# Will this change to a Trainium2 kernel pass its check?

The kernel runs 3 model parts in a row (eva02, sana, gemma270) on the 8 cores of one Trainium2 chip. It is written with Tile and Bass and kept as a source tree under src/, which a build step joins into one file. The check builds it, runs it in the instruction-level simulator with the race detector on, and compares the outputs with a reference. The source before the change passes.

## The change

~~~diff
--- a/src/common/stream.py
+++ b/src/common/stream.py
@@ -1,4 +1,5 @@
 from src.common.arena import BF16, SLOTS, SLOT
+DEPTH = 4
 class Load:
     def __init__(self, shape, parts):
         self.shape, self.parts = shape, parts
@@ -8,7 +9,7 @@
         self.filled = [tc.alloc_semaphore(f"filled{i}") for i in range(SLOTS)]
         self.level = [0] * SLOTS
         self.slots = [arena.place(f"slot{i}", [128, SLOT // 2], BF16, "ring", i * SLOT) for i in range(SLOTS)]
-        self.fences = {}
+        self.fences, self.flight = {}, []
         self.loads, self.issued, self.taken, self.credit, self.target = [], 0, 0, {}, {}
     def add(self, loads):
         self.loads += loads
@@ -42,8 +43,11 @@
                     self.nc.sync.wait_ge(lane.sem, count)
             view = self.view(n)
             for pick, src in self.loads[n].parts:
+                if len(self.flight) >= DEPTH:
+                    self.nc.sync.wait_ge(*self.flight[-DEPTH])
                 self.nc.sync.dma_start(out=pick(view), in_=src).then_inc(self.filled[n % SLOTS], 16)
                 self.level[n % SLOTS] += 16
+                self.flight.append((self.filled[n % SLOTS], self.level[n % SLOTS]))
             self.target[n] = self.level[n % SLOTS]
             s.hold(s.pe, max(s.pe.n, 1), self.slot(n))
             self.issued += 1
~~~

## Review

The diff adds DEPTH and a sync wait on the fill counted DEPTH parts back in src/common/stream.py. This read of the whole file asks who waits on the filled semaphores, how a slot is refilled, and what stands ahead of the new wait on the sync engine.

~~~text
$ cat -n src/common/stream.py | sed -n '1,80p'
1	from src.common.arena import BF16, SLOTS, SLOT
2	class Load:
3	    def __init__(self, shape, parts):
4	        self.shape, self.parts = shape, parts
5	class Stream:
6	    def __init__(self, tc, arena):
7	        self.nc, self.arena = tc.nc, arena
8	        self.filled = [tc.alloc_semaphore(f"filled{i}") for i in range(SLOTS)]
9	        self.level = [0] * SLOTS
10	        self.slots = [arena.place(f"slot{i}", [128, SLOT // 2], BF16, "ring", i * SLOT) for i in range(SLOTS)]
11	        self.fences = {}
12	        self.loads, self.issued, self.taken, self.credit, self.target = [], 0, 0, {}, {}
13	    def add(self, loads):
14	        self.loads += loads
15	    def fence(self, name):
16	        self.fences[name] = len(self.loads)
17	    def lift(self, name, s, lane, count):
18	        del self.fences[name]
19	        self.pump(s, after=(lane, count))
20	    def slot(self, n):
21	        return self.slots[n % SLOTS]
22	    def view(self, n):
23	        shape = self.loads[n].shape
24	        size = 1
25	        for d in shape:
26	            size *= d
27	        flat = self.slot(n)[:, 0:size]
28	        if len(shape) == 1:
29	            return flat
30	        names = " ".join("abc"[:len(shape)])
31	        return flat.rearrange(f"p ({names}) -> p {names}", **dict(zip("abc", shape)))
32	    def pump(self, s, upto=None, after=None):
33	        if after:
34	            self.nc.sync.wait_ge(after[0].sem, after[1])
35	        while self.issued < min([upto or len(self.loads), len(self.loads), *self.fences.values()]):
36	            n = self.issued
37	            if n >= SLOTS:
38	                if n - SLOTS not in self.credit:
39	                    return
40	                lane, count = self.credit[n - SLOTS]
41	                if lane is not None:
42	                    self.nc.sync.wait_ge(lane.sem, count)
43	            view = self.view(n)
44	            for pick, src in self.loads[n].parts:
45	                self.nc.sync.dma_start(out=pick(view), in_=src).then_inc(self.filled[n % SLOTS], 16)
46	                self.level[n % SLOTS] += 16
47	            self.target[n] = self.level[n % SLOTS]
48	            s.hold(s.pe, max(s.pe.n, 1), self.slot(n))
49	            self.issued += 1
50	    def peek(self, n):
51	        return self.view(n)
52	    def landed(self, n):
53	        return self.filled[n % SLOTS], self.target[n]
54	    def take(self, s):
55	        n = self.taken
56	        self.taken += 1
57	        s.pe.wait_dma(self.filled[n % SLOTS], self.target[n])
58	        s.late.append((self.slot(n), lambda: n in self.credit))
59	        return n, self.view(n)
60	    def give(self, s, n, count):
61	        self.credit[n] = (s.pe, count)
62	        s.hold(s.pe, count, self.slot(n))
63	        self.pump(s)
64	    def settle(self):
65	        self.credit = {n: (None, 0) for n in self.credit}
66	def by_rows(src, k0, k1, pick=lambda v: v, cols=None, step=1):
67	    src = src[:, :] if cols is None else src[:, cols]
68	    out = []
69	    for k in range(k0, k1, step):
70	        n = min(step, k1 - k)
71	        part = src[k * 128:(k + n) * 128, :].rearrange("(k p) c -> p k c", k=n)
72	        out.append((lambda v, a=k - k0, b=k - k0 + n: pick(v)[:, a:b], part))
73	    return out
~~~

Stream.pump gives every part 16 on one semaphore per slot, and take waits at line 57 for the full target; the new wait can stop at a partial level inside a load. Hazards: a partial count reached by later parts' increments, a blocked sync queue, a semaphore reset. Which loads have several parts, and where are stream, by_rows and settle used?

~~~text
$ grep -rnE 'by_rows|Load\(|settle\(|\.lift\(|\.fence\(|stream\.(add|pump)|SLOTS|Stream\(|\.level|\.filled|landed\(' src
src/sana/layer.py:11:    env.stream.lift("states", s, s.pe, s.pe.n)
src/sana/layer.py:29:    env.stream.settle()
src/sana/layer.py:34:    env.stream.settle()
src/sana/layer.py:53:    env.stream.settle()
src/sana/layer.py:69:    env.stream.settle()
src/sana/loads.py:1:from src.common.stream import Load, by_rows
src/sana/loads.py:3:    return Load((3, 1152), by_rows(w, 3 * u, 3 * u + 3))
src/sana/loads.py:8:        out.append(Load((n, 1440), by_rows(g("w_mup"), k, k + n)))
src/sana/loads.py:11:    out.append(Load((3, 1152), by_rows(w, 9, 11) + [(lambda v: v[0:32, 2], w[1408:1440, :])]))
src/schedule.py:20:    st.fence("stats")
src/schedule.py:26:    st.fence("states")
src/common/arena.py:3:SLOT, SLOTS = 7168, 14
src/common/arena.py:4:SIZES = {"consts": 6656, "rows": 5120, "cache": 34816, "land": 19520, "work": 46272, "ring": SLOTS * SLOT}
src/common/stream.py:1:from src.common.arena import BF16, SLOTS, SLOT
src/common/stream.py:8:        self.filled = [tc.alloc_semaphore(f"filled{i}") for i in range(SLOTS)]
src/common/stream.py:9:        self.level = [0] * SLOTS
src/common/stream.py:10:        self.slots = [arena.place(f"slot{i}", [128, SLOT // 2], BF16, "ring", i * SLOT) for i in range(SLOTS)]
src/common/stream.py:21:        return self.slots[n % SLOTS]
src/common/stream.py:37:            if n >= SLOTS:
src/common/stream.py:38:                if n - SLOTS not in self.credit:
src/common/stream.py:40:                lane, count = self.credit[n - SLOTS]
src/common/stream.py:45:                self.nc.sync.dma_start(out=pick(view), in_=src).then_inc(self.filled[n % SLOTS], 16)
src/common/stream.py:46:                self.level[n % SLOTS] += 16
src/common/stream.py:47:            self.target[n] = self.level[n % SLOTS]
src/common/stream.py:52:    def landed(self, n):
src/common/stream.py:53:        return self.filled[n % SLOTS], self.target[n]
src/common/stream.py:57:        s.pe.wait_dma(self.filled[n % SLOTS], self.target[n])
src/common/stream.py:64:    def settle(self):
src/common/stream.py:66:def by_rows(src, k0, k1, pick=lambda v: v, cols=None, step=1):
src/common/env.py:11:        self.lanes, self.stream, self.consts = Lanes(tc), Stream(tc, arena), Consts(tc, arena)
src/gemma270/layer.py:17:    env.stream.settle()
src/gemma270/loads.py:1:from src.common.stream import Load, by_rows
src/gemma270/loads.py:5:    return [Load((t1 - t0, 256), [(lambda v: v, g("k_past")[b, 0].rearrange("(p t) e -> p t e", p=128)[:, t0:t1, :])])]
src/gemma270/loads.py:7:    out = [Load((n, 1024), by_rows(g("w_q"), k, k + n)) for k, n in ((0, 3), (3, 2))]
src/gemma270/loads.py:8:    out.append(Load((2, 5, 256), [x for i, n in enumerate(("w_k", "w_v")) for x in by_rows(g(n), 0, 5, lambda v, i=i: v[:, i], step=5)]))
src/gemma270/loads.py:9:    out += [Load((n, 640), by_rows(g("w_o"), k, k + n, step=2)) for k, n in ((0, 5), (5, 3))]
src/gemma270/loads.py:10:    out.append(Load((2, 5, 256), [x for i, n in enumerate(("w_gate", "w_up")) for x in by_rows(g(n), 0, 5, lambda v, i=i: v[:, i], step=5)]))
src/gemma270/loads.py:11:    out.append(Load((2, 640), by_rows(g("w_down"), 0, 2, step=2)))
src/build.py:50:            ours = isinstance(n, ast.ImportFrom) and (n.level or (n.module or "").split(".")[0] == "src")
src/eva02/layer.py:12:    env.stream.settle()
(55 lines in all)
~~~

The grep showed gemma270 and sana loads of several parts (sana/loads.py:3 gives three) and cut the list before all of eva02, whose layer.py appeared. In schedule.py, which names fences at lines 20 and 26, what order do the models' loads take on the stream?

~~~text
$ cat -n src/schedule.py | sed -n '1,60p'
1	from src.common import exchange
2	from src.common.outputs import Gathered
3	from src.eva02 import layer as eva02_layer
4	from src.eva02 import loads as eva02_loads
5	from src.eva02 import plan as eva02_plan
6	from src.gemma270 import layer as gemma_layer
7	from src.gemma270 import loads as gemma_loads
8	from src.gemma270 import plan as gemma_plan
9	from src.sana import layer as sana_layer
10	from src.sana import loads as sana_loads
11	from src.sana import plan as sana_plan
12	def add_loads(env):
13	    e, s, g = (lambda n: env.ins["eva02_" + n]), (lambda n: env.ins["sana_" + n]), (lambda n: env.ins["gemma270_" + n])
14	    eva, sana, st = eva02_loads.loads(e), sana_loads.loads(s), env.stream
15	    st.add(eva[:10])
16	    st.add(gemma_loads.keys(g, 0))
17	    st.add(eva[10:])
18	    st.add(gemma_loads.keys(g, 1))
19	    st.add(sana[:5])
20	    st.fence("stats")
21	    st.add(sana[5:9])
22	    st.add(gemma_loads.keys(g, 2))
23	    st.add(sana[9:12])
24	    st.add(gemma_loads.keys(g, 3))
25	    st.add(sana[12:15])
26	    st.fence("states")
27	    st.add(sana[15:])
28	    st.add(gemma_loads.weights(g))
29	def run(env, outs):
30	    add_loads(env)
31	    t = env.arena.place_all(eva02_plan.PLAN | sana_plan.PLAN | gemma_plan.plan())
32	    y0, y1 = (Gathered(env, f"y{i}", t[n], w, outs[i]) for i, (n, w) in enumerate((("y", 1024), ("y1", 1152))))
33	    with exchange.opened(env.tc, t, [y0.rows, y1.rows]) as cc:
34	        ex = exchange.Exchange(env.tc, cc)
35	        sana_layer.enter_section(env, t, ex, eva02_layer.run(env, t, ex))
36	        y0.send(ex)
37	        up = sana_layer.attention_section(env, t, ex)
38	        y0.store(ex)
39	        sana_layer.mlp_sections(env, t, ex, up)
40	        y1.send(ex)
41	        y1.store(ex)
42	        gemma_layer.attention_section(env, t, ex)
43	        gemma_layer.mlp_sections(env, t, ex, outs[2])
~~~

The earlier grep was cut before it showed how eva02, seen only at layer.py line 12, builds its loads. Which Load and by_rows lines does the eva02 folder hold, with how many parts each?

~~~text
$ grep -rnE 'Load|by_rows|stream|for .* in ' src/eva02
src/eva02/mixing.py:11:        for w in waits:
src/eva02/mixing.py:13:        self.ahead = [self._dots(ch, r) for r in range(2)]
src/eva02/mixing.py:15:        for w in waits:
src/eva02/mixing.py:18:        for r in range(9):
src/eva02/mixing.py:29:        for w in self.s_read[k]:
src/eva02/mixing.py:31:        for h in range(2):
src/eva02/mixing.py:39:        for h in range(2):
src/eva02/mixing.py:52:        for b in range(2):
src/eva02/mixing.py:53:            for h in range(2):
src/eva02/mixing.py:61:            for w in self.rec_read:
src/eva02/layer.py:7:    for i in range(4):
src/eva02/layer.py:12:    env.stream.settle()
src/eva02/layer.py:16:    env.stream.settle()
src/eva02/layer.py:20:    env.stream.settle()
src/eva02/layer.py:25:    env.stream.settle()
src/eva02/project.py:10:        self.load, _ = env.stream.take(s)
src/eva02/project.py:14:        for k in ks:
src/eva02/project.py:15:            for j in range(4):
src/eva02/project.py:32:        for w in self.free.get(TURN[u], []):
src/eva02/project.py:36:        for w in self.free.get(("turn", b), []):
src/eva02/project.py:51:        for w in free:
src/eva02/project.py:53:        for j in range(4):
src/eva02/gate.py:10:    for n in range(first, last):
src/eva02/gate.py:14:            loads[j] = [env.stream.take(s) for _ in range(2)]
src/eva02/gate.py:15:        for w in read.get(pair, []):
src/eva02/gate.py:17:        for i in range(2):
src/eva02/gate.py:19:        for i in range(2):
src/eva02/gate.py:20:            for k in range(8):
src/eva02/gate.py:26:                env.stream.give(s, loads[j][i][0], done[i])
src/eva02/gate.py:38:    for pair, readers in read.items():
src/eva02/plan.py:39:PLAN |= {f"{h}{i}": ([128, 8, 128], BF16, "cache", 8192 * n + 2048 * i) for n, h in enumerate("ab") for i in range(4)}
src/eva02/attention.py:14:    env.stream.pump(s, 14, after=(s.pe, pr.last))
src/eva02/attention.py:18:    for u in ((K, 0), (Q, 0)):
src/eva02/attention.py:32:    env.stream.give(s, pr.load, pr.last)
src/eva02/attention.py:63:    for i in range(2):
src/eva02/attention.py:67:    s.uses(*(t[n] for n in names), env.consts.half, env.consts.first)
src/eva02/scores.py:9:        for w in list(free) + self.read.get(pair, []):
src/eva02/scores.py:11:        for h in range(2):
src/eva02/scores.py:27:        for w in self.read[bank // 2]:
src/eva02/scores.py:31:        for h in range(2):
(89 lines in all)
~~~

schedule.py puts ten eva loads first, then a gemma270 key load, and line 14 calls eva02_loads.loads; the eva02 grep was cut before its file of loads. The first fourteen loads carry the first waits. How many parts does each eva02 load have, and in what order?

~~~text
$ cat -n src/eva02/loads.py | sed -n '1,40p'
1	from src.common.stream import Load, by_rows
2	def loads(g):
3	    qkv = [part for i, n in enumerate(("w_q", "w_k", "w_v")) for part in by_rows(g(n), 0, 8, lambda v, i=i: v[:, i], step=8)]
4	    out = [Load((3, 8, 128), qkv)]
5	    for a, b in ((0, 3), (3, 6), (6, 8)):
6	        out.append(Load((b - a, 1024), by_rows(g("w_o"), a, b)))
7	    for j in range(3):
8	        out += [Load((8, 448), by_rows(g(n), 0, 8, cols=slice(j * 448, j * 448 + 448), step=2)) for n in ("w_gate", "w_up")]
9	    for u in range(3):
10	        out.append(Load((3, 1024), by_rows(g("w_down"), 3 * u, 3 * u + 3)))
11	    w = g("w_down")
12	    out.append(Load((2, 1024), [(lambda v: v[:, 0], w[1152:1280, :]), (lambda v: v[0:64, 1], w[1280:1344, :])]))
13	    return out
~~~

eva02/loads.py:3-4 gives load 0 three parts on slot 0, so the part at index 4 waits for filled0 at 16 while index 1 and 2 also raise filled0. Which library lines say how the race detector treats a wait that other DMA increments can satisfy?

~~~text
$ grep -rnE '[Ss]emaphore race|sem_race|SemaphoreRace|semaphore.*(race|ambig|unordered)|race.*semaphore|race.?detect' lib/concourse
(library or docs, not printed)
~~~

The grep in lib/concourse pointed to race_detector.pyi, where line 42 declares a semaphore race class. Hazard one is filled0 at 16 while parts of index 1 to 3 may be in flight. Which semaphore behaviour does that stub describe as a race?

~~~text
$ cat -n lib/concourse/race_detector.pyi | sed -n '1,70p'
(library or docs, not printed)
~~~

The lines of the stub that were read declare the class and give no rule for a semaphore race, so that question is open. Hazard one still rests on how partial increments of several transfers on filled0 are judged. Which pages in docs state when a wait on a shared DMA semaphore races?

~~~text
$ grep -rnE 'SemaphoreRace|semaphore race|(in flight|outstanding|partial|two DMAs|several DMAs|same semaphore|one semaphore).*(semaphore|DMA|wait|count)|(DMA|wait|count).*(in flight|outstanding|same semaphore|one semaphore)' docs
(library or docs, not printed)
~~~

The grep in docs pointed to 05-dma-engines.md line 152: full counts matter, and a wait for 16 times k may pass before that transfer has landed when another, in flight with it, shares the semaphore. Does the text around it tell when the simulator reports this, or exempt one queue in order?

~~~text
$ cat -n docs/trainium-docs/engines/05-dma-engines.md | sed -n '140,176p'
(library or docs, not printed)
~~~

05-dma-engines.md line 152 says early completions of a second transfer can fill a shared count, and those lines gave no exemption for one queue and did not say when the simulator reports this. Which lines of docs say what the race detector itself does with such an intermediate wait?

~~~text
$ grep -rnE '([Rr]ace detector|[Ss]imulator|CoreSim|RaceCondition).{0,160}(semaphore|in flight|intermediate|increment)|(semaphore|in flight|intermediate|increment).{0,160}([Rr]ace detector|RaceCondition)' docs
(library or docs, not printed)
~~~

The grep gave no rule on intermediate waits, but its hit at 05-dma-engines.md line 528, with those of the earlier grep at lines 508 and 516, points to a table of DMA rules. Does a row of that table settle whether transfers on one sync queue may share a semaphore and be waited for part way?

~~~text
$ cat -n docs/trainium-docs/engines/05-dma-engines.md | sed -n '496,530p'
(library or docs, not printed)
~~~

Row 514 asks for a dedicated semaphore that stands at 0 when a DMA first uses it, and for waits at multiples of 16; the rows read give no exemption for transfers on the sync queue that share one. Which lines of lib/concourse state what raises a semaphore race, or how a wait below the issued total is proved?

~~~text
$ grep -rnE 'SemaphoreRace|(can|could|may|might) (also )?(be satisfied|satisfy)|CompletionProof|in.flight.*(same|one|shared) sem|wait.*(ambiguous|between increments|intermediate)' lib/concourse
(library or docs, not printed)
~~~

The last grep showed only names and a custom ring all-gather comment that a count target can be met by a mix of engines; the detector's rule was not shown. If parts 1 and 2 of load 0 are still free to raise filled0, does the check report a semaphore race at the first new wait?

## Verdict

1. The change makes sync wait in pump, before each part from the fifth on, for the level recorded four parts earlier.
2. Before, src/common/stream.py:57 waited for target[n], set at line 47 after all parts of a load: a full count. A refill waits for the old load's credit (lines 37-42).
3. src/schedule.py:15 adds the first ten eva loads ahead of all others. src/eva02/loads.py:3-4 gives load 0 three parts, from three weights with eight rows of blocks at step 8. All raise filled0 by 16 (stream.py:45), to 16, 32 and 48. Load 1 has three parts on slot 1.
4. The fifth part, the second of load 1, therefore waits for filled0 at 16. The second and third parts of load 0 are issued with no wait between them; if they are still in flight at this wait, their increments can also make up 16. The DMA page, line 152, says that with two transfers in flight on one semaphore such a count can be reached before the earlier one has fully landed, and its lines exempt no single queue.
5. Data: the new wait releases no reader or writer of a slot; line 57 still needs the full target, and lines 37-42 still stand. Wrong bytes are unlikely.
6. Deadlock: the wait names a part already issued ahead on sync, which needs no later instruction there, so it likely ends.
7. Open: the detector's rule was not found in the stubs. The ambiguous count weighs most, and the run likely stops with a semaphore race.

Forecast: semaphore race.

## The check

~~~text
tile_stack_eva02_sana_gemma270.py: 42 modules, 1768 lines
E   concourse.bass_interp.WorkerRaceCondition: Worker process crashed during simulation: 1 (exit code 1), 2 (exit code 1), 3 (exit code 1), 4 (exit code 1), 7 (exit code 1), 8 (exit code 1)
E   Worker 1 raised bass_rust.SemaphoreRace: SP (I-2674) waits for semaphore $110 filled1 >= 16, which can be met by SP (I-2666) (incremented it to 16) and also by SP (I-2670) (incremented it to 48): on hardware the wait may pass after either.
E   (The other workers' errors are in this exception's `raised`, and on stderr.)
1 failed
~~~

## Finding the cause

The check answered that filled1 at 16 is ambiguous, between increments to 16 and 48; filled0 was not what worker 1 reported. The earlier grep of src/eva02 showed a pump with an after wait at attention.py line 14. Which loads are issued before it, and does it order load 0's parts?

~~~text
$ cat -n src/eva02/attention.py | sed -n '1,36p'
1	from src.common.warm import spin
2	from src.eva02.mixing import Mixing
3	from src.eva02.project import K, Q, V, Projections
4	from src.eva02.scores import Maxima
5	from src.gemma270 import cache
6	def run(env, s, t):
7	    pr, mx, mix = Projections(env, s, t), Maxima(env, s, t), Mixing(env, s, t)
8	    warm = lambda bank, n: spin(env.nc, s, env.arena, bank, env.consts.ident, t["raw"][:, K, 0:512], n, [])
9	    pr.finish((K, 0))
10	    pr.finish((Q, 0))
11	    pr.turn((K, 0))
12	    pr.finish((K, 1))
13	    pr.turn((Q, 0))
14	    env.stream.pump(s, 14, after=(s.pe, pr.last))
15	    pr.matmuls((V, 0), range(2))
16	    pr.turn((K, 1))
17	    pr.matmuls((V, 0), range(2, 5))
18	    for u in ((K, 0), (Q, 0)):
19	        s.pe.wait(*pr.turned[u])
20	    mx.unit(0, 0, 0, [pr.read[K, 1]])
21	    pr.finish((V, 0), range(5, 8))
22	    mx.unit(1, 0, 1, [pr.read[V, 0], pr.read[Q, 0]])
23	    pr.matmuls((Q, 1), range(4))
24	    mx.unit(2, 0, 0)
25	    pr.finish((Q, 1), range(4, 8))
26	    mx.unit(3, 0, 1)
27	    pr.matmuls((V, 1), range(3))
28	    pr.turn((Q, 1), on_pool=True)
29	    s.pe.wait(*pr.turned[K, 1])
30	    mx.unit(0, 1, 0)
31	    pr.finish((V, 1), range(3, 8))
32	    env.stream.give(s, pr.load, pr.last)
33	    cache.load_values(env, s, t, s.pe, pr.last)
34	    mx.unit(1, 1, 1)
35	    pr.values(0, 6, pr.free[6])
36	    mx.unit(2, 1, 0)
~~~

attention.py:14 pumps with upto at 14 (loads 0 to 13) after the matrix engine's count pr.last; those lines did not show which loads went before it or whether load 0 was waited for. Which lines of src pump, wait for filled levels, or use DEPTH or flight?

~~~text
$ grep -rnE '\.pump\(|landed\(|filled|wait_dma|DEPTH|flight' src
src/common/rowbias.py:13:        s.pe.wait_dma(self.landed, 16 * len(self.entries))
src/common/stream.py:2:DEPTH = 4
src/common/stream.py:9:        self.filled = [tc.alloc_semaphore(f"filled{i}") for i in range(SLOTS)]
src/common/stream.py:12:        self.fences, self.flight = {}, []
src/common/stream.py:20:        self.pump(s, after=(lane, count))
src/common/stream.py:46:                if len(self.flight) >= DEPTH:
src/common/stream.py:47:                    self.nc.sync.wait_ge(*self.flight[-DEPTH])
src/common/stream.py:48:                self.nc.sync.dma_start(out=pick(view), in_=src).then_inc(self.filled[n % SLOTS], 16)
src/common/stream.py:50:                self.flight.append((self.filled[n % SLOTS], self.level[n % SLOTS]))
src/common/stream.py:56:    def landed(self, n):
src/common/stream.py:57:        return self.filled[n % SLOTS], self.target[n]
src/common/stream.py:61:        s.pe.wait_dma(self.filled[n % SLOTS], self.target[n])
src/common/stream.py:67:        self.pump(s)
src/common/lanes.py:13:    def wait_dma(self, sem, n):
src/common/consts.py:34:        s.dve.wait_dma(self.landed, 16)
src/common/vectors.py:25:        s.pe.wait_dma(self.landed, self.total)
src/eva02/attention.py:14:    env.stream.pump(s, 14, after=(s.pe, pr.last))
src/eva02/own_norm.py:13:    env.stream.pump(s, 1)
src/eva02/own_norm.py:34:        s.dve.wait_dma(env.sem(f"x{i}"), 16)
src/eva02/own_norm.py:74:    s.pe.wait_dma(*env.stream.landed(0))
src/eva02/own_norm.py:85:    s.dve.wait_dma(*env.stream.landed(0))
src/eva02/own_norm.py:91:    s.pool.wait_dma(env.sem("angles"), 64)
src/eva02/mlp_in.py:8:    s.pe.wait_dma(env.sem("x_own"), 16)
~~~

The grep showed own_norm.py:13 pumping load 0 alone and line 74 waiting for its full level, so filled0 was complete before attention.py:14. A patch that waits for complete earlier loads must not wait for its own. sana/loads.py was seen in part: does any load there have more than four parts?

~~~text
$ cat -n src/sana/loads.py | sed -n '1,20p'
1	from src.common.stream import Load, by_rows
2	def three(w, u):
3	    return Load((3, 1152), by_rows(w, 3 * u, 3 * u + 3))
4	def loads(g):
5	    out = [three(g(n), u) for n in ("w_k", "w_v", "w_q", "w_o") for u in range(3)]
6	    for k in range(0, 9, 2):
7	        n = min(2, 9 - k)
8	        out.append(Load((n, 1440), by_rows(g("w_mup"), k, k + n)))
9	    out += [three(g("w_mdown"), u) for u in range(3)]
10	    w = g("w_mdown")
11	    out.append(Load((3, 1152), by_rows(w, 9, 11) + [(lambda v: v[0:32, 2], w[1408:1440, :])]))
12	    return out
~~~

The read of sana/loads.py answered that its loads have at most three parts, and eva02/loads.py:8 gives four, so a part DEPTH back always lies in an earlier load there. Does waiting for the complete target of that earlier load, in place of the partial level, let the check pass?

Worker 1 reports that sync's wait for filled1 at 16 can be met by the transfer that raised it to 16 or by the one that raised it to 48. Load 1 has three parts on slot 1 (src/eva02/loads.py:5-6, counts 16, 32 and 48). The change's append at stream.py:50 records each part's own level and line 47 waits for it when later parts of the load are already issued. Filled0 was safe: own_norm.py:13 pumps load 0 alone, line 74 waits for landed(0) on the matrix engine, and attention.py:14 pumps on after that engine's count. The patch records the load's number and waits for landed of that earlier load, whose full target no proper subset of its parts can reach.

~~~diff
--- a/src/common/stream.py
+++ b/src/common/stream.py
@@ -43,11 +43,11 @@
                     self.nc.sync.wait_ge(lane.sem, count)
             view = self.view(n)
             for pick, src in self.loads[n].parts:
-                if len(self.flight) >= DEPTH:
-                    self.nc.sync.wait_ge(*self.flight[-DEPTH])
+                if len(self.flight) >= DEPTH and self.flight[-DEPTH] < n:
+                    self.nc.sync.wait_ge(*self.landed(self.flight[-DEPTH]))
                 self.nc.sync.dma_start(out=pick(view), in_=src).then_inc(self.filled[n % SLOTS], 16)
                 self.level[n % SLOTS] += 16
-                self.flight.append((self.filled[n % SLOTS], self.level[n % SLOTS]))
+                self.flight.append(n)
             self.target[n] = self.level[n % SLOTS]
             s.hold(s.pe, max(s.pe.n, 1), self.slot(n))
             self.issued += 1
~~~

The check likely passes. Each new sync wait names the full target of an earlier load, with every part already issued, so no other increment can meet it and it needs no later sync instruction. At most DEPTH parts stay in flight, and takers' waits are unchanged.

~~~text
tile_stack_eva02_sana_gemma270.py: 42 modules, 1768 lines
Relative error of output 0 in the simulator: 4.780e-03
Relative error of output 1 in the simulator: 4.270e-03
Relative error of output 2 in the simulator: 5.753e-03
1 passed
~~~

The fix was run again with one part left out at a time (lines of the changed kernel):
- src/common/stream.py:46: needed; without it: E   TypeError: BassEngine.wait_ge() argument after * must be an iterable, not int
- src/common/stream.py:50: needed; without it: E   TypeError: '<' not supported between instances of 'tuple' and 'int'

## Why

In src/common/stream.py each part raises its slot's filled semaphore by 16. The change made sync wait for the level recorded four parts back, while later parts of that load were already issued. Worker 1 raised SemaphoreRace: filled1 >= 16 can be met by the increment to 16 or by the one to 48. With landed of the earlier load as the target, the check passed; both leave-one-out runs ended in a TypeError and isolate nothing.

The forecast was right, but its example, filled0, was safe: own_norm.py:13 pumps load 0 alone, line 74 has the matrix engine wait for its full count, and attention.py:14 pumps on after that engine's count.

In these runs, a wait for one part's level failed where later parts of its load could still raise the semaphore, and waits for a load's full target held.

Read before the verdict: src/common/stream.py:1-80, src/schedule.py:1-60, src/eva02/loads.py:1-40, lib/concourse/race_detector.pyi:1-70, docs/trainium-docs/engines/05-dma-engines.md:140-176, docs/trainium-docs/engines/05-dma-engines.md:496-530.
